# Will this change to a Trainium2 kernel pass its check?

The kernel runs 3 model parts in a row (gemma, jetmoe, whisper) on the 8 cores of one Trainium2 chip. It is written with Tile and Bass and kept as a source tree under src/, which a build step joins into one file. The check builds it, runs it in the instruction-level simulator with the race detector on, and compares the outputs with a reference. The source before the change passes.

## The change

~~~diff
--- a/src/common/exchange.py
+++ b/src/common/exchange.py
@@ -81,7 +81,7 @@
         self._sent()
         self.unread.append((lane, EVERY_PAIR, [src for _, src in every]))
         return Arrival(self, slot, EVERY_PAIR, [dst for dst, _ in every])
-    def root(self, place, src, landing, tracked=False, settle=False):
+    def root(self, place, src, landing, tracked=False):
         slot, lane, topology = self.arrivals.pop(0), None if tracked else self._lane(), self.net.topology
         self.unread_by_root += [] if tracked else [(lane, src)]
         for arm, rank in topology.arms(POOL):
@@ -93,9 +93,13 @@
             self.cc.remote_dma(
                 place(rank), src, remote_sem=slot, pid=root.pnc, routing_id=root.rid, dma_engine_mask=mask, **how
             )
-            for sent_on, source in self.unread_by_root if settle else ():
-                self.cc.wait_inc(sent_on, mask.bit_count(), acquire_for_writing=[source])
         self._sent()
+    def settle_root(self):
+        for arm, rank in self.net.topology.arms(POOL):
+            if rank:
+                count = self.net.topology.engines(arm, 0).bit_count()
+                for sent_on, source in self.unread_by_root:
+                    self.cc.wait_inc(sent_on, count, acquire_for_writing=[source])
     def _settle_oldest(self):
         lane, count, sources = self.unread.pop(0)
         self.cc.wait_inc(lane, count, acquire_for_writing=sources, block_collective=True)
--- a/src/common/plan.py
+++ b/src/common/plan.py
@@ -115,14 +115,14 @@
         "shared_rows": (6, 7),
         "gathered": (1, 2, 3, 4, 5, 7),
         "cut": ({"vector": 0, "scalar": 1}, {"vector": 2, "scalar": 3}, {"vector": 4}, {"scalar": 5}),
-        "turned": ((6, 7), (6, 7), (6, 7), (6, 7)),
-        "sums": ({"vector": 0, "scalar": 1}, {"vector": 2, "scalar": 3}, {"vector": 2}, {"scalar": 3}),
+        "turned": ((6, 7), (6, 7), (4, 5), (4, 5)),
+        "sums": ({"vector": 0, "scalar": 1}, {"vector": 2, "scalar": 3}, {"vector": 1}, {"scalar": 1}),
     },
     "whisper": {
-        "ln_rows": 5,
-        "b_qkv": 4,
-        "hT": (7, 5),
-        "x_own": 4,
+        "ln_rows": 3,
+        "b_qkv": 0,
+        "hT": (0, 2),
+        "x_own": 7,
         "qk": 6,
         "v": 7,
         "qkT": 5,
@@ -132,6 +132,8 @@
         "self_mix": 5,
         "memT": (0, 1),
         "kv": (2, 3, 4),
+        "memT_first": (0, 2),
+        "kv_first": (3, 4),
         "kv_last": (6, 7),
         "columns": (5, 6),
         "gram": 7,
--- a/src/jetmoe/combine.py
+++ b/src/jetmoe/combine.py
@@ -62,7 +62,7 @@
             return near[ts(rank % 2, OWN), rank // 2, :]
         return far[0][ts(rank - IN_SBUF[i], OWN), :]
     landing = [near[:], *(rows[:, :] for rows in far)]
-    k.ex.root(place, near[0:OWN, 0, :], landing, settle=i == len(BATCHES) - 1)
+    k.ex.root(place, near[0:OWN, 0, :], landing)
 def store(k, i):
     cols, n = batch_columns(i), IN_SBUF[i] * QOWN
     out = k.out[:, cols].rearrange("(b q) f -> b q f", b=TB)
--- a/src/jetmoe/down.py
+++ b/src/jetmoe/down.py
@@ -38,6 +38,11 @@
             mm = down_matmul(k, piece[:, ts(a * cols + c, P)], fb, blk)
             sems = [ends[blk]] if fb == NF - 1 and blk in ends else []
             p.signal(mm, *(sems + [p.freed] * ((a, c) == order[-1])))
+def windows(k, g, at, n):
+    if g < LAST:
+        return k.yw[:, at : at + n]
+    at -= k.yw.shape[1]
+    return k.yw_late[:, at : at + n]
 def cut_windows(k, p, g, name):
     if name not in CUT_BANKS[g]:
         return
@@ -47,13 +52,15 @@
     sums = SUMS.of_bank(k.bank[b], n)
     for c in range(N_CORES):
         src = sums[:, :, bass.ds(k.start_of[c], WIN)].rearrange("p a (u r) -> p a u r", u=2)
-        dst = k.yw[:, at : at + n, :, c, :]
+        dst = windows(k, g, at, n)[:, :, :, c, :]
         last = nc.vector.tensor_copy(dst, src) if name == "vector" else nc.scalar.copy(dst, src)
     last.then_inc(p.cut[g], 1)
 def turn_windows(k, p, g):
     nc, ident = k.nc, k.const.ident
     first, n = GROUPS[g]
-    nc.tensor.wait_ge(p.cut[g], len(CUT_BANKS[g]))
+    for other in range(N_GROUPS):
+        if other == g or other >= LAST and g >= LAST:
+            nc.tensor.wait_ge(p.cut[other], len(CUT_BANKS[other]))
     if g == 0:
         nc.tensor.wait_ge(p.sent, TB)
     elif TURN_BANKS[g] == TURN_BANKS[g - 1]:
@@ -61,7 +68,8 @@
     for u, b in enumerate(TURN_BANKS[g]):
         tb = k.bank[b][:].bitcast(BF16)
         for a in range(n):
-            mm = nc.tensor.transpose(tb[:, ts(a, P)], k.yw[:, first + a, u].rearrange("p s r -> p (s r)"), ident[:])
+            rows = windows(k, g, first + a, 1)[:, 0, u].rearrange("p s r -> p (s r)")
+            mm = nc.tensor.transpose(tb[:, ts(a, P)], rows, ident[:])
             p.signal(mm, *[p.turned[g]] * (a == n - 1))
 def copy_rows(k, p, g, name):
     u, width = ("vector", "scalar").index(name), GROUPS[g][1] * P
@@ -96,21 +104,21 @@
                 cut_windows(k, p, g, name)
                 copy_rows(k, p, g, name)
         k.nc.gpsimd.wait_ge(p.freed, SEND_BEHIND)
+def rest_section(k, p):
+    done = {(p.full[3], 1): [k.hid, k.bank[4], k.bank[5], *piece_slots(k, FIRST, len(DOWN))]}
+    with critical(k, "rest", done):
+        down_pieces(k, p, range(FIRST, len(DOWN)))
+def last_cuts_section(k, p):
+    with critical(k, "last_cuts", {(p.cut[2], 1): [k.bank[4], k.hT], (p.cut[3], 1): [k.bank[5], k.hT]}):
+        for name in ("vector", "scalar"):
+            for g in (2, 3):
+                cut_windows(k, p, g, name)
 def last_rows_section(k, p):
-    b = k.bank
-    done = {
-        (p.rows[3], 2): [k.y_send[LAST], k.yw, k.const.ident, b[6], b[7]],
-        (p.full[3], 1): [k.hid, *piece_slots(k, FIRST, len(DOWN))],
-        (p.cut[2], 1): [b[4]],
-        (p.cut[3], 1): [b[5]],
-    }
+    done = {(p.rows[3], 2): [k.y_send[LAST], k.hT, k.const.ident, k.bank[4], k.bank[5]]}
     with critical(k, "last_rows", done):
-        down_pieces(k, p, range(FIRST, len(DOWN)))
         for g in (2, 3):
             turn_windows(k, p, g)
         for name in ("vector", "scalar"):
             for g in (2, 3):
-                cut_windows(k, p, g, name)
-            for g in (2, 3):
                 copy_rows(k, p, g, name)
 
--- a/src/jetmoe/order.py
+++ b/src/jetmoe/order.py
@@ -8,7 +8,7 @@
     evacuate_gathered, evacuate_tile, gather_tile, norm_scale, slot_scales, slot_scales_prepare, sum_squares,
     transpose_tile,
 )
-from src.jetmoe.down import down_section, last_rows_section
+from src.jetmoe.down import down_section, last_cuts_section, last_rows_section, rest_section
 from src.jetmoe.loads import keep_own_rows, load_own_gates, load_shared
 from src.jetmoe.overflow import dense, load_flag, overflow_counts, overflow_flag, overflow_limits, overflow_product
 from src.jetmoe.plan import open_exchange, place_early, place_experts, place_routed, place_send, place_start
@@ -97,9 +97,13 @@
     k.map.free("sg", "hs_all")
     shared_rows_exchange(k)
     k.arrivals = [send_rows(k, i) for i in range(LAST)]
+def rest(k):
+    rest_section(k, k.p)
+    k.map.free(*(f"slot{i}" for i in range(RING)), "routed")
+def last_cuts(k):
+    last_cuts_section(k, k.p)
 def last_rows(k):
     last_rows_section(k, k.p)
-    k.map.free(*(f"slot{i}" for i in range(RING)), "routed")
     k.arrivals.append(send_rows(k, LAST))
 def collect_first(k):
     for i in range(LAST):
--- a/src/jetmoe/plan.py
+++ b/src/jetmoe/plan.py
@@ -2,7 +2,7 @@
 from src.common.ring import Ring
 from src.common.types import F32, I32, N_CORES, P
 from src.jetmoe.config import (
-    BATCHES, CAP, D, DSL, E, FSJ, FSL, IN_SBUF, ND, NF, N_BANKS, OWN, PIECE, RING, T, TB, batch_width,
+    BATCHES, CAP, D, DSL, E, FSJ, FSL, GROUPS, IN_SBUF, LAST, ND, NF, N_BANKS, OWN, PIECE, RING, T, TB, batch_width,
 )
 def place_gates(k):
     k.gates = k.map.tile("gates", "gates", [P, TB, E])
@@ -59,7 +59,10 @@
 def place_routed(k):
     k.map.free("xT")
     k.hid = k.map.tile("routed", "hid", [P, NF, CAP])
-    k.yw = k.map.tile("routed", "yw", [P, ND, 2, N_CORES, 16])
+    early = sum(GROUPS[LAST - 1])
+    k.yw = k.map.tile("routed", "yw", [P, early, 2, N_CORES, 16])
+    late = k.hT[:].rearrange("p j s -> p (j s)")[:, 0 : (ND - early) * 2 * N_CORES * 16]
+    k.yw_late = late.rearrange("p (a u c r) -> p a u c r", u=2, c=N_CORES, r=16)
 def place_send(k):
     k.map.free("shared")
     k.y_send = [k.map.tile("send", f"y_send{i}", [P, 2, batch_width(i)]) for i in range(len(BATCHES))]
--- a/src/schedule.py
+++ b/src/schedule.py
@@ -9,8 +9,8 @@
 from src.jetmoe.config import D as D_JETMOE, EARLY, LAST, OWN, RING, TB, batch_columns
 from src.jetmoe.loads import load_gates, load_ring, weight_pieces
 from src.jetmoe.order import (
-    begin_start, collect_first, end, fall_back, first_part, fourth_part, gate_projection, gather, last_rows, last_sums,
-    last_tiles, load_counts, rows, second_part, shared_tile, third_part, turn_half, up_projection,
+    begin_start, collect_first, end, fall_back, first_part, fourth_part, gate_projection, gather, last_cuts, last_rows,
+    last_sums, last_tiles, load_counts, rest, rows, second_part, shared_tile, third_part, turn_half, up_projection,
 )
 from src.jetmoe.plan import add_slots, place_gates, place_last_bank, place_ring
 from src.whisper.config import D as D_WHISPER
@@ -94,7 +94,7 @@
         sum_batch(j, i)
         hand_on(j, i)
     handed_on = j.last_sum
-    last_rows(j)
+    rest(j)
     spread_vectors(w)
     place_middle(w)
     load_second(w, handed_on)
@@ -102,15 +102,19 @@
     collect_first(j)
     background(w)
 def whisper(j, w):
+    def expert_layer_end():
+        last_sums(j)
+        end(j)
+        place_late(w)
     place_small(w)
-    first_norm(w, lambda: last_sums(j))
-    end(j)
-    place_late(w)
-    self_attention(w)
+    first_norm(w, lambda: last_cuts(j))
+    last_rows(j)
+    self_attention(w, expert_layer_end)
     first_residual(w)
     store(j, 0)
     queries(w)
     store(j, 1)
+    j.ex.settle_root()
     store(j, 2)
     cross_half(w)
     whisper_mlp(w)
--- a/src/whisper/cross_kv.py
+++ b/src/whisper/cross_kv.py
@@ -5,7 +5,7 @@
 from src.whisper.prologue import vector_units
 def transpose(k, f, half):
     def unit():
-        pt = k.map.bank("memT", [P, 5, P], BF16, turn=half)
+        pt = k.map.bank(k.mem_banks, [P, 5, P], BF16, turn=half)
         k.last = turn(k.nc, k.const.ident, [(pt[:, a, :], k.mem[f][:, 5 * half + a :: NK]) for a in range(5)])
         dst = k.memT[:, 5 * half : 5 * half + 5, ts(f, P)]
         return lambda: copy(k.nc, (DVE, ACT)[half], dst, pt[:])
@@ -60,7 +60,7 @@
 def reads(name, pending):
     return pending[0] == "T" and name[0] != "T" and pending[1] == name[1]
 def kv_units(k):
-    k.kv_banks, turns = "kv", count()
+    turns = count()
     def bank(shape):
         return k.map.bank(k.kv_banks, shape, turn=next(turns))
     units = vector_units(k, bank)
--- a/src/whisper/order.py
+++ b/src/whisper/order.py
@@ -26,25 +26,25 @@
     feature_columns(k, k.rowsA, k.lnA, k.map.bank("ln_rows", [P, NK, 2]))()
     qkv_bias(k)
 def background(k):
+    k.mem_banks, k.kv_banks = "memT_first", "kv_first"
     k.bg = Background(k, kv_units(k), reads)
     k.late = late_loads(k)
     k.middle = middle_loads(k)
 def first_norm(k, meanwhile):
     ln1_normalize(k)
-    k.bg.run("T00 T01")
-    k.warm(3, 4)
+    k.warm(4, 3)
     ln1_transpose(k)
+    k.warm(3, 3)
     meanwhile()
-    out = residual_columns(k)
     project_qkv(k, 0)
     project_qkv(k, 1)
-    out()
     evacuate_qk(k)
     swap_c(k)
     project_qkv(k, 2)
-def self_attention(k):
+def self_attention(k, meanwhile):
     run = k.bg.run
     self_transposes(k)
+    run("T00 T01")
     self_scores(k, 0)
     self_scores(k, 1)
     evacuate_v(k)
@@ -67,6 +67,9 @@
     k.warm(1, 4)
     self_mix_c(k)
     gather_mix_c(k)
+    residual_columns(k)()
+    meanwhile()
+    k.mem_banks, k.kv_banks = "memT", "kv"
     row_tables(k)
     clear_middle_head(k)
     run("K10 K11 T21")
~~~

## Review

The diff moves the last down pieces, cuts and turns of src/jetmoe/down.py into three sections and places yw_late in k.hT. The question is how the sections signal and which waits turn_windows and copy_rows make in the old source.

~~~text
$ cat -n src/jetmoe/down.py | sed -n '1,80p'
1	import concourse.bass as bass
2	from src.common.matmul import copy
3	from src.common.steps import critical, step
4	from src.common.types import ACT, BF16, DVE, N_CORES, P, ts
5	from src.jetmoe.config import (
6	    COMPLETE, CUT_BANKS, DOWN, DOWN_BANKS, GROUPS, LAST, NF, N_BANKS, N_GROUPS, N_PIECES, PER_BANK, SEND_BEHIND, SUMS, TB,
7	    TURN_BANKS, WIN, in_batch,
8	)
9	from src.jetmoe.routed import slots_matmul
10	from src.jetmoe.shared import shared_down_products, take_shared_rows
11	def down_place(blk):
12	    return next((b, blk - first) for b, (first, n) in enumerate(DOWN_BANKS) if first <= blk < first + n)
13	def down_matmul(k, w, fb, blk):
14	    b, slot = down_place(blk)
15	    return slots_matmul(
16	        k, SUMS.one(k.bank[b:], slot), w, k.hid[:, fb, :],
17	        first=fb == 0, start=fb == 0 and slot == 0, stop=fb == NF - 1,
18	    )
19	def down_order(n):
20	    _, rows, col, cols = DOWN[n]
21	    groups = [GROUPS[g] for g in range(N_GROUPS) if COMPLETE[g] == n]
22	    spans = [range(first - col, first - col + count) for first, count in groups] or [range(cols)]
23	    return [(a, c) for span in spans for a in range(rows) for c in span]
24	def see_hidden(k, p, banks):
25	    if banks > p.seen:
26	        k.nc.tensor.wait_ge(p.upped, banks)
27	        p.seen = banks
28	def down_pieces(k, p, pieces):
29	    for n in pieces:
30	        row, _, col, cols = DOWN[n]
31	        piece = k.ring.take(k.nc.tensor, 2 * N_PIECES + n)
32	        order = down_order(n)
33	        ends = {sum(GROUPS[g]) - 1: p.full[g] for g in range(N_GROUPS) if COMPLETE[g] == n}
34	        for a, c in order:
35	            fb, blk = row + a, col + c
36	            need = max(down_place(blk)[0], fb // PER_BANK) + 1
37	            see_hidden(k, p, need)
38	            mm = down_matmul(k, piece[:, ts(a * cols + c, P)], fb, blk)
39	            sems = [ends[blk]] if fb == NF - 1 and blk in ends else []
40	            p.signal(mm, *(sems + [p.freed] * ((a, c) == order[-1])))
41	def cut_windows(k, p, g, name):
42	    if name not in CUT_BANKS[g]:
43	        return
44	    nc, b = k.nc, CUT_BANKS[g][name]
45	    at, n = DOWN_BANKS[b]
46	    getattr(nc, name).wait_ge(p.full[g], 1)
47	    sums = SUMS.of_bank(k.bank[b], n)
48	    for c in range(N_CORES):
49	        src = sums[:, :, bass.ds(k.start_of[c], WIN)].rearrange("p a (u r) -> p a u r", u=2)
50	        dst = k.yw[:, at : at + n, :, c, :]
51	        last = nc.vector.tensor_copy(dst, src) if name == "vector" else nc.scalar.copy(dst, src)
52	    last.then_inc(p.cut[g], 1)
53	def turn_windows(k, p, g):
54	    nc, ident = k.nc, k.const.ident
55	    first, n = GROUPS[g]
56	    nc.tensor.wait_ge(p.cut[g], len(CUT_BANKS[g]))
57	    if g == 0:
58	        nc.tensor.wait_ge(p.sent, TB)
59	    elif TURN_BANKS[g] == TURN_BANKS[g - 1]:
60	        nc.tensor.wait_ge(p.rows[g - 1], 2)
61	    for u, b in enumerate(TURN_BANKS[g]):
62	        tb = k.bank[b][:].bitcast(BF16)
63	        for a in range(n):
64	            mm = nc.tensor.transpose(tb[:, ts(a, P)], k.yw[:, first + a, u].rearrange("p s r -> p (s r)"), ident[:])
65	            p.signal(mm, *[p.turned[g]] * (a == n - 1))
66	def copy_rows(k, p, g, name):
67	    u, width = ("vector", "scalar").index(name), GROUPS[g][1] * P
68	    i, at = in_batch(g)
69	    src, dst = k.bank[TURN_BANKS[g][u]][:].bitcast(BF16)[:, 0:width], k.y_send[i][:, u, at : at + width]
70	    step(getattr(k.nc, name), [(p.turned[g], u + 1)], lambda: copy(k.nc, (DVE, ACT)[u], dst, src), p.rows[g])
71	FIRST = COMPLETE[1] + 1
72	SHARED_BEHIND = {n: n - 1 for n in range(1, TB + 1)}
73	TURN_BEHIND = COMPLETE[0] + 2
74	def piece_slots(k, first, end):
75	    return k.ring.holding(2 * N_PIECES + first, 2 * N_PIECES + end)
76	def down_section(k, p):
77	    b = k.bank
78	    done = {
79	        (p.sent, TB): [k.s_send, k.hs_all, k.wsd],
80	        (p.rows[0], 2): [k.y_send[0], b[0], b[1]],
~~~

down.py lines 28 to 70 show cuts waiting on p.full, turns on p.cut, and, where turn banks repeat, on p.rows; which groups LAST covers was not shown. The names come from src/jetmoe/config.py by line 5. The question here is what DOWN_BANKS, GROUPS, LAST, COMPLETE, DOWN and BATCHES hold.

~~~text
$ cat -n src/jetmoe/config.py | sed -n '1,80p'
1	from src.common.matmul import Accumulators
2	from src.common.plan import BANKS
3	from src.common.types import EIGHT, N_CORES, P
4	T = 512
5	TB = T // P
6	D = 2048
7	ND = D // P
8	E = 8
9	F = 2816
10	NF = F // P
11	FS = 1408
12	FSL = FS // N_CORES
13	FSA, FSB = P, FSL - P
14	FSJ = FSL // 16
15	DSL = D // N_CORES
16	OWN = T // N_CORES
17	QOWN = OWN // TB
18	EPS = 1e-5
19	CAP = 168
20	WIN = 32
21	STRIDE = 170
22	PER_BANK = 3
23	SUMS = Accumulators(PER_BANK, CAP, STRIDE)
24	N_BANKS = 8
25	UNIT = 2048
26	PIECE = 2 * UNIT
27	N_PIECES = ND * F // PIECE
28	BLOCKS_PER_PIECE = PIECE // P
29	RING = 11
30	EARLY = 5
31	BLOCKS_BEFORE = 11
32	GROUPS = ((0, 6), (6, 4), (10, 3), (13, 3))
33	N_GROUPS = len(GROUPS)
34	DOWN_BANKS = ((0, 3), (3, 3), (6, 2), (8, 2), (10, 3), (13, 3))
35	CUT_BANKS, TURN_BANKS, SUM_BANKS = (BANKS["jetmoe"][name] for name in ("cut", "turned", "sums"))
36	BATCHES = ((0,), (1,), (2, 3))
37	LAST = 2
38	IN_SBUF = (2, 4, 8)
39	DOWN = (
40	    [(r, 2, 0, 16) for r in range(0, 10, 2)]
41	    + [(r, 4, 0, 6) for r in range(10, 22, 4)]
42	    + [(r, 6, 6, 4) for r in range(10, 22, 6)]
43	    + [(r, 4, 10, 6) for r in range(10, 22, 4)]
44	)
45	COMPLETE = (7, 9, 12, 12)
46	SEND_BEHIND = 2 * N_PIECES + COMPLETE[1]
47	def input_shard_spec():
48	    return {
49	        "w_gate": (EIGHT, None, None),
50	        "w_up": (EIGHT, None, None),
51	        "w_down": (EIGHT, None, None),
52	        "w_sg": (None, EIGHT),
53	        "w_su": (None, EIGHT),
54	        "w_sd": (None, EIGHT),
55	    }
56	def batch_columns(i):
57	    first, (last, n) = GROUPS[BATCHES[i][0]][0], GROUPS[BATCHES[i][-1]]
58	    return slice(first * P, (last + n) * P)
59	def batch_width(i):
60	    return batch_columns(i).stop - batch_columns(i).start
61	def in_batch(g):
62	    i = next(i for i, groups in enumerate(BATCHES) if g in groups)
63	    return i, GROUPS[g][0] * P - batch_columns(i).start
~~~

config.py lines 32 to 46 show LAST is 2, batch 2 is groups 2 and 3, bank 4 and bank 5 hold their blocks, both complete at piece 12. SUM_BANKS from line 35 changes to bank 1 in both last entries. The question is how src/jetmoe/combine.py, a hunk of the diff, uses those banks and the root exchange.

~~~text
$ cat -n src/jetmoe/combine.py | sed -n '1,80p'
1	from src.common.exchange import dealt
2	from src.common.handover import store_on_root
3	from src.common.matmul import copy, product, turn_out
4	from src.common.types import ACT, ALU, BF16, DVE, F32, P, SP, ts
5	from src.jetmoe.config import BATCHES, CAP, E, GROUPS, IN_SBUF, OWN, QOWN, SUM_BANKS, TB, WIN, batch_columns, in_batch
6	def owned_mask(k):
7	    k.mask_own = k.map.tile("route", "mask_own", [OWN, E], BF16)
8	    k.nc.vector.tensor_scalar(k.mask_own[:], k.gates_own[:], 0.0, None, ALU.not_equal)
9	def owned_products(k):
10	    for i, (lhsT, rhs) in enumerate(((k.own_before[:], k.total[:]), (k.lower[0:OWN, 0:OWN], k.mask_own[:]))):
11	        product(k.nc, k.route_ps[0:OWN, 32 + i * E : 32 + (i + 1) * E], lhsT, rhs)
12	def owned_positions(k):
13	    k.own_pos = k.map.tile("route", "own_pos", [OWN, 2, E], F32)
14	    copy(k.nc, DVE, k.own_pos[:].rearrange("m a e -> m (a e)"), k.route_ps[0:OWN, 32 : 32 + 2 * E])
15	def weigh_rows(k):
16	    nc, tile = k.nc, k.map.tile
17	    ext, loc, r1, weight = (tile("route", name, [OWN, E], F32) for name in ("ext", "loc", "r1", "weight"))
18	    nc.vector.tensor_scalar(ext[:], k.own_pos[:, 0, :], float(CAP - WIN), 0.0, ALU.subtract, ALU.max)
19	    nc.vector.tensor_tensor(loc[:], k.own_pos[:, 1, :], ext[:], ALU.add)
20	    nc.vector.scalar_tensor_tensor(r1[:], loc[:], 1.0, k.mask_own[:], ALU.add, ALU.mult)
21	    copy(nc, DVE, weight[:], k.gates_own[:])
22	    k.q = tile("route", "q", [OWN, 2, E, 16], BF16)
23	    index = k.iota1[0:OWN, 0:WIN].rearrange("p (u r) -> p u r", u=2)
24	    for e in range(E):
25	        nc.vector.tensor_scalar(
26	            k.q[:, :, e, :], index, r1[:, e : e + 1], weight[:, e : e + 1], ALU.is_equal, ALU.mult
27	        )
28	def weigh_turn(k):
29	    turn_out(k, "weigh", ACT, k.weigh[:], [k.q[:, u].rearrange("p e r -> p (e r)") for u in range(2)])
30	def send_rows(k, i):
31	    return k.ex.everyone(k.y_recv[i][:], k.y_send[i][:], tracked=i == 0, **dealt(2))
32	def sum_places(k, g):
33	    width, (_, at) = GROUPS[g][1] * P // len(SUM_BANKS[g]), in_batch(g)
34	    for n, (name, b) in enumerate(SUM_BANKS[g].items()):
35	        yield slice(at + n * width, at + (n + 1) * width), k.bank[b][0:OWN, 0:width], name
36	def start_sums(k, g):
37	    at = batch_columns(in_batch(g)[0]).start
38	    for cols, ob, _ in sum_places(k, g):
39	        sx = k.sx[:, at + cols.start : at + cols.stop]
40	        k.nc.tensor.matmul(ob, k.pair[:], sx, start=True, stop=False, skip_group_check=True)
41	def finish_sums(k, g):
42	    rows = k.y_recv[in_batch(g)[0]]
43	    for cols, ob, _ in sum_places(k, g):
44	        for u in range(2):
45	            k.nc.tensor.matmul(
46	                ob, k.weigh[:, u, :], rows[:, u, cols], start=False, stop=u == 1, skip_group_check=True
47	            )
48	def copy_sums(k, g):
49	    for cols, ob, name in sum_places(k, g):
50	        k.last_sum = copy(k.nc, DVE if name == "vector" else ACT, k.near[in_batch(g)[0]][0:OWN, 0, cols], ob)
51	def sum_batch(k, i):
52	    for g in BATCHES[i]:
53	        start_sums(k, g)
54	    k.arrivals[i].wait()
55	    for g in BATCHES[i]:
56	        finish_sums(k, g)
57	        copy_sums(k, g)
58	def collect(k, i):
59	    near, far = k.near[i], k.far[i]
60	    def place(rank):
61	        if rank < IN_SBUF[i]:
62	            return near[ts(rank % 2, OWN), rank // 2, :]
63	        return far[0][ts(rank - IN_SBUF[i], OWN), :]
64	    landing = [near[:], *(rows[:, :] for rows in far)]
65	    k.ex.root(place, near[0:OWN, 0, :], landing, settle=i == len(BATCHES) - 1)
66	def store(k, i):
67	    cols, n = batch_columns(i), IN_SBUF[i] * QOWN
68	    out = k.out[:, cols].rearrange("(b q) f -> b q f", b=TB)
69	    near = [(out[b, 0:n, :].rearrange("(a q) f -> q a f", q=2 * QOWN), k.near[i][b:P:TB, :, :]) for b in range(TB)]
70	    far = [(out[:, n:P, :], rows[:, :].rearrange("(q b) f -> b q f", b=TB)) for rows in k.far[i]]
71	    store_on_root(k, {SP: near + far})
~~~

combine.py lines 51 to 57 start sums of a whole batch before finishing any, and line 35 gives each group its SUM_BANKS bank at column 0. With groups 2 and 3 both on bank 1, the two starts could overlay. The question is whether last_sums of src/jetmoe/order.py, in the diff, goes through sum_batch or sums one group at a time.

~~~text
$ cat -n src/jetmoe/order.py | sed -n '70,135p'
70	    shared_tile(k, last - 1)
71	    slot_scales_prepare(k)
72	    turn_half(k, last, 1)
73	    slot_scales(k)
74	    evacuate_gathered(k, (ND - 1, *range(0, 4)))
75	    shared_products(k, last)
76	    evacuate_gathered(k, range(4, BLOCKS_BEFORE))
77	    for b in range(last):
78	        shared_turn(k, b, k.hs[b])
79	    keep_own_rows(k)
80	def fall_back(k):
81	    with k.tc.If(k.overflows > 0, label="dense"):
82	        dense(k)
83	def gate_projection(k, *hand_over):
84	    place_experts(k)
85	    k.p = Pipeline(k)
86	    open_exchange(k, *hand_over)
87	    gate_section(k, k.p)
88	def up_projection(k):
89	    arrivals = shared_gather(k)
90	    place_routed(k)
91	    up_section(k, k.p)
92	    for arrival in arrivals:
93	        arrival.wait()
94	    place_send(k)
95	def rows(k):
96	    down_section(k, k.p)
97	    k.map.free("sg", "hs_all")
98	    shared_rows_exchange(k)
99	    k.arrivals = [send_rows(k, i) for i in range(LAST)]
100	def last_rows(k):
101	    last_rows_section(k, k.p)
102	    k.map.free(*(f"slot{i}" for i in range(RING)), "routed")
103	    k.arrivals.append(send_rows(k, LAST))
104	def collect_first(k):
105	    for i in range(LAST):
106	        collect(k, i)
107	def last_sums(k):
108	    sum_batch(k, LAST)
109	    collect(k, LAST)
110	def end(k):
111	    k.ex.settle()
112	    k.map.free("rows", "early", "send", "arrive")
~~~

The bank entries for both groups of batch 2 are bank 1 in the changed plan, and the last hunk of order.py also moves the map.free of the ring slots and routed from last_rows to rest. The question is which lines in the whole of src/ call sum_batch, start_sums, finish_sums, copy_sums, sum_places, or read SUM_BANKS.

~~~text
$ grep -rnE 'sum_batch|start_sums|finish_sums|copy_sums|sum_places|SUM_BANKS|"sums"|in_batch\(|def last_sums' src
src/jetmoe/down.py:68:    i, at = in_batch(g)
src/jetmoe/config.py:35:CUT_BANKS, TURN_BANKS, SUM_BANKS = (BANKS["jetmoe"][name] for name in ("cut", "turned", "sums"))
src/jetmoe/config.py:61:def in_batch(g):
src/jetmoe/route.py:62:    sums = tile("route", "sums", [P, 2], F32)
src/jetmoe/order.py:4:    collect, owned_mask, owned_positions, owned_products, send_rows, sum_batch, weigh_rows, weigh_turn,
src/jetmoe/order.py:107:def last_sums(k):
src/jetmoe/order.py:108:    sum_batch(k, LAST)
src/jetmoe/combine.py:5:from src.jetmoe.config import BATCHES, CAP, E, GROUPS, IN_SBUF, OWN, QOWN, SUM_BANKS, TB, WIN, batch_columns, in_batch
src/jetmoe/combine.py:32:def sum_places(k, g):
src/jetmoe/combine.py:33:    width, (_, at) = GROUPS[g][1] * P // len(SUM_BANKS[g]), in_batch(g)
src/jetmoe/combine.py:34:    for n, (name, b) in enumerate(SUM_BANKS[g].items()):
src/jetmoe/combine.py:36:def start_sums(k, g):
src/jetmoe/combine.py:37:    at = batch_columns(in_batch(g)[0]).start
src/jetmoe/combine.py:38:    for cols, ob, _ in sum_places(k, g):
src/jetmoe/combine.py:41:def finish_sums(k, g):
src/jetmoe/combine.py:42:    rows = k.y_recv[in_batch(g)[0]]
src/jetmoe/combine.py:43:    for cols, ob, _ in sum_places(k, g):
src/jetmoe/combine.py:48:def copy_sums(k, g):
src/jetmoe/combine.py:49:    for cols, ob, name in sum_places(k, g):
src/jetmoe/combine.py:50:        k.last_sum = copy(k.nc, DVE if name == "vector" else ACT, k.near[in_batch(g)[0]][0:OWN, 0, cols], ob)
src/jetmoe/combine.py:51:def sum_batch(k, i):
src/jetmoe/combine.py:53:        start_sums(k, g)
src/jetmoe/combine.py:56:        finish_sums(k, g)
src/jetmoe/combine.py:57:        copy_sums(k, g)
src/schedule.py:8:from src.jetmoe.combine import store, sum_batch
src/schedule.py:94:        sum_batch(j, i)
src/common/plan.py:119:        "sums": ({"vector": 0, "scalar": 1}, {"vector": 2, "scalar": 3}, {"vector": 2}, {"scalar": 3}),
~~~

order.py line 108 has last_sums call sum_batch(LAST), so the overlay is reached. The hazards named are bank 1 shared by groups 2 and 3, whisper banks against live jetmoe banks, the hT lifetime under yw_late, and the later settle order. The plan.py hunk leads to src/common/plan.py, read from its first line.

~~~text
$ cat -n src/common/plan.py | sed -n '1,80p'
1	SBUF_BYTES = 212_832
2	BANK_BYTES = 2048
3	N_BANKS = 8
4	def _stack(base, sizes):
5	    spans = {}
6	    for name, size in sizes.items():
7	        spans[name] = (base, size)
8	        base += size
9	    return spans
10	def _end(spans, name):
11	    return sum(spans[name])
12	_GEMMA = _stack(
13	    0,
14	    {
15	        "hid0": 18432,
16	        "hid1": 18432,
17	        "hid2": 18432,
18	        "hid3": 18432,
19	        "wo": 9216,
20	        "h2": 18432,
21	        "wr": 9216,
22	        "w0": 24576,
23	        "w1": 24576,
24	        "w2": 24576,
25	        "work": 22400,
26	        "keep": 4288,
27	        "gates": 256,
28	    },
29	)
30	_ALL = {"const": (_end(_GEMMA, "gates"), 1568)}
31	_GEMMA["w1_down"] = (_GEMMA["w1"][0], 8064)
32	_GEMMA["rows"] = (_GEMMA["w2"][0], 18432)
33	_GEMMA["mine"] = (_end(_GEMMA, "rows"), 4736)
34	def _slots(*places):
35	    spans = [(_GEMMA[name][0] + offset + 8192 * i, 8192) for name, offset, count in places for i in range(count)]
36	    return {f"slot{i}": span for i, span in enumerate(spans)}
37	_JETMOE = {
38	    **_slots(("w1", 8064, 2), ("wr", 0, 1), ("hid0", 0, 2), ("hid1", 0, 2), ("hid2", 0, 2), ("hid3", 0, 2)),
39	    "shared": (_GEMMA["work"][0], 16896),
40	    "early": (_GEMMA["work"][0] + 16896, 5504),
41	    "gates": _GEMMA["gates"],
42	    "route": (_GEMMA["h2"][0], 4512),
43	    "hidden": (_GEMMA["h2"][0], 3200),
44	    "zeros": (_GEMMA["wr"][0] + 8192, 1024),
45	    "hs_all": (_GEMMA["hid3"][0] + 16384, 11264),
46	    "arrive": (_GEMMA["h2"][0], 8192),
47	    "near": (_GEMMA["h2"][0] + 8192, 10240),
48	    "xT": (_GEMMA["w0"][0], 16384),
49	    "routed": (_GEMMA["w0"][0], 16384),
50	    "rows": (_GEMMA["w0"][0] + 16384, 16256),
51	    "sg": (_GEMMA["rows"][0], 14784),
52	    "temp": (_GEMMA["mine"][0], 3584),
53	    "keep": _GEMMA["keep"],
54	    "send": (_GEMMA["work"][0], 8192),
55	    "dense_a": (_GEMMA["hid3"][0] + 16384, 11264),
56	    "dense_b": (_GEMMA["rows"][0], 11264),
57	    "dense_w": (_GEMMA["h2"][0], 18432),
58	}
59	def _on(name, offset, size):
60	    return (_JETMOE[name][0] + offset, size)
61	_WHISPER = {
62	    "x": (_end(_JETMOE, "temp"), 2560),
63	    "load1": _on("sg", 0, 18432),
64	    "load2": _on("hs_all", 0, 11264),
65	    "load3": _on("shared", 8192, 8704),
66	    "keep": _on("keep", 0, 4288),
67	    "temp": _on("temp", 0, 3584),
68	    "w_mid": _on("slot5", 0, 18432),
69	    "w_up": _on("slot7", 0, 18432),
70	    "w_down": _on("slot3", 0, 18432),
71	    "memT": _on("slot9", 0, 16384),
72	    "kv": _on("routed", 0, 16384),
73	    "land": _on("slot0", 0, 16384),
74	    "small": _on("slot2", 0, 8192),
75	    "residual": _on("early", 0, 5504),
76	    "late1": _on("rows", 0, 12288),
77	    "residual2": _on("rows", 12288, 3968),
78	    "late2": _on("arrive", 0, 8192),
79	}
80	PLAN = {"all": _ALL, "gemma": _GEMMA, "jetmoe": _JETMOE, "whisper": _WHISPER}
~~~

The same file holds the bank table that the diff edits. The question is which banks the whisper entries near lines 81 to 150 give to the steps that now run before last_rows and last_sums.

~~~text
$ cat -n src/common/plan.py | sed -n '81,155p'
81	BANKS = {
82	    "gemma": {
83	        "xT": (0, 1, 6),
84	        "k": 2,
85	        "v": 3,
86	        "q": (4, 5),
87	        "rot": 7,
88	        "scores": 6,
89	        "pT": 1,
90	        "mix": 7,
91	        "g_a2": 0,
92	        "g_m2": 2,
93	        "y": (2, 3),
94	        "row_y": 1,
95	        "row_x": 7,
96	        "row_z": 0,
97	        "sum_y": 0,
98	        "sum_x": 6,
99	        "sum_z": 0,
100	        "x1T": 0,
101	        "r2": 6,
102	        "w_gate": (4, 2),
103	        "w_up": (5, 3),
104	        "w_gate_section": (0, 2, 4),
105	        "w_up_section": (1, 3, 5),
106	        "y2": (6, 7),
107	    },
108	    "jetmoe": {
109	        "route": 5,
110	        "weigh": 4,
111	        "all": tuple(range(N_BANKS)),
112	        "x_turned": 6,
113	        "shared": 0,
114	        "shared_turned": 6,
115	        "shared_rows": (6, 7),
116	        "gathered": (1, 2, 3, 4, 5, 7),
117	        "cut": ({"vector": 0, "scalar": 1}, {"vector": 2, "scalar": 3}, {"vector": 4}, {"scalar": 5}),
118	        "turned": ((6, 7), (6, 7), (6, 7), (6, 7)),
119	        "sums": ({"vector": 0, "scalar": 1}, {"vector": 2, "scalar": 3}, {"vector": 2}, {"scalar": 3}),
120	    },
121	    "whisper": {
122	        "ln_rows": 5,
123	        "b_qkv": 4,
124	        "hT": (7, 5),
125	        "x_own": 4,
126	        "qk": 6,
127	        "v": 7,
128	        "qkT": 5,
129	        "qkcT": 7,
130	        "self_scores": (6, 5, 7),
131	        "self_pT": 6,
132	        "self_mix": 5,
133	        "memT": (0, 1),
134	        "kv": (2, 3, 4),
135	        "kv_last": (6, 7),
136	        "columns": (5, 6),
137	        "gram": 7,
138	        "cq_rows": 0,
139	        "cq_gb": 5,
140	        "cq": 7,
141	        "cqT": 7,
142	        "cqcT": 5,
143	        "cross_scores": (0, 3),
144	        "cross_pT": (0, 1, 3, 4),
145	        "norm": 0,
146	        "cross_mix": (2, 5),
147	        "upgb": 4,
148	        "x2T": 7,
149	        "up": (0, 1, 2, 3, 4),
150	        "spread3": 6,
151	        "down": (7, 5, 0),
152	        "reduce": 4,
153	    },
154	}
~~~

Grep showed sum_batch called at src/schedule.py line 94, and the diff edits that file. The question is what stands between the last rows and the last sums in the schedule.

~~~text
$ cat -n src/schedule.py | sed -n '50,125p'
50	    turn_half(j, 0, 0)
51	    last_share(g)
52	    gather(j, 0)
53	    output_columns(g, 2)
54	    turn_half(j, 0, 1)
55	    gather(j, 1)
56	    turn_half(j, 1, 0)
57	    output_columns(g, 3)
58	    load_counts(j)
59	    place_last_bank(j)
60	    turn_half(j, 1, 1)
61	    shared_tile(j, 0)
62	    gather(j, 2)
63	    turn_half(j, 2, 0)
64	    shared_tile(j, 1)
65	    turn_half(j, 2, 1)
66	    end_gemma(g)
67	def jetmoe(g, j, w):
68	    store_gemma(g, range(NT - 1))
69	    look_back(g.nc, [g.out_all[NT - 1]])
70	    add_slots(j, RING)
71	    load_ring(j, EARLY, RING)
72	    store_gemma(g, [NT - 1])
73	    last_tiles(j)
74	    g.map.free("rows")
75	    j.map.free("hidden")
76	    fall_back(j)
77	    j.map.free("keep", "temp")
78	    place_x(w)
79	    gate_projection(j, w.x_landing)
80	    load_ring(j, RING, None)
81	    up_projection(j)
82	def jetmoe_to_whisper(j, w):
83	    def hand_on(k, i):
84	        cols = batch_columns(i)
85	        n = min(cols.stop, D_WHISPER) - cols.start
86	        if n > 0:
87	            to_everyone(k.ex, w.x_landing, slice(cols.start, cols.start + n), k.near[i][0:OWN:TB, 0, 0:n])
88	    rows(j)
89	    place_first(w)
90	    load_first(w)
91	    w.warm = Warm(w, j.warm.zeros)
92	    before_x(w)
93	    for i in range(LAST):
94	        sum_batch(j, i)
95	        hand_on(j, i)
96	    handed_on = j.last_sum
97	    last_rows(j)
98	    spread_vectors(w)
99	    place_middle(w)
100	    load_second(w, handed_on)
101	    open_exchange(w)
102	    collect_first(j)
103	    background(w)
104	def whisper(j, w):
105	    place_small(w)
106	    first_norm(w, lambda: last_sums(j))
107	    end(j)
108	    place_late(w)
109	    self_attention(w)
110	    first_residual(w)
111	    store(j, 0)
112	    queries(w)
113	    store(j, 1)
114	    store(j, 2)
115	    cross_half(w)
116	    whisper_mlp(w)
117	def run_program(g, j, w):
118	    gemma(g, j)
119	    gemma_to_jetmoe(g, j)
120	    jetmoe(g, j, w)
121	    jetmoe_to_whisper(j, w)
122	    whisper(j, w)
~~~

yw_late lies over k.hT by the diff's src/jetmoe/plan.py hunk. The question is where hT of jetmoe is placed, freed and used.

~~~text
$ grep -rnE '\bhT\b|map\.free\(|def bank\(|\.bank = |place_last_bank' src
src/jetmoe/dispatch.py:8:    junk = k.hT[:].rearrange("p j s -> p (j s)")[:, 0:D]
src/jetmoe/dispatch.py:51:            k.hT[:, j, :], gather_place(k, j), k.gT[:, j : j + 1], k.slot_rstd[:], ALU.mult, ALU.mult
src/jetmoe/order.py:48:    k.map.free("route")
src/jetmoe/order.py:97:    k.map.free("sg", "hs_all")
src/jetmoe/order.py:102:    k.map.free(*(f"slot{i}" for i in range(RING)), "routed")
src/jetmoe/order.py:112:    k.map.free("rows", "early", "send", "arrive")
src/jetmoe/plan.py:40:    k.hT = m.tile("rows", "hT", [P, ND, CAP])
src/jetmoe/plan.py:46:    k.bank = [None, *(m.bank("all", [P, 512], turn=i) for i in range(1, N_BANKS))]
src/jetmoe/plan.py:47:def place_last_bank(k):
src/jetmoe/plan.py:60:    k.map.free("xT")
src/jetmoe/plan.py:64:    k.map.free("shared")
src/jetmoe/routed.py:37:                k, SUMS.one(k.bank, f), w, k.hT[:, j, :],
src/jetmoe/routed.py:70:    used = [k.hsT, k.hs_last, k.sg_last, k.rstd, k.const.ident, k.sg, k.hT, k.gT, k.slot_rstd, *k.bank]
src/jetmoe/routed.py:82:    done = {(p.started, 1): [k.hid, *k.bank, *slots], (p.upped, N_BANKS): [k.sg, k.hT]}
src/whisper/cross_kv.py:64:    def bank(shape):
src/whisper/plan.py:54:    k.hT = m.tile("small", "hT", [P, NK, T])
src/whisper/self_attn.py:12:    accumulate(k.nc, ps, [(k.hT[:, a, :], k.w_qkv[n][:, a, :]) for a in range(NK)])
src/whisper/layer_norm.py:20:    pt = k.map.bank("hT", [P, 6, T], BF16)
src/whisper/layer_norm.py:21:    pt2 = k.map.bank("hT", [P, 4, T], BF16, turn=1)
src/whisper/layer_norm.py:25:        affine(k.nc, DVE if a < 6 else ACT, k.hT[:, a, :], places[a], k.lnA[:, a, 0:1], k.lnA[:, a, 1:2])
src/schedule.py:15:from src.jetmoe.plan import add_slots, place_gates, place_last_bank, place_ring
src/schedule.py:59:    place_last_bank(j)
src/schedule.py:74:    g.map.free("rows")
src/schedule.py:75:    j.map.free("hidden")
src/schedule.py:77:    j.map.free("keep", "temp")
src/gemma/order_mlp.py:76:        k.map.free("work")
src/gemma/order_mlp.py:77:    k.map.free(f"hid{t}")
src/gemma/order_mlp.py:79:        k.map.free("wo", "w0", "w1_down")
src/gemma/order_mlp.py:84:    k.map.free("keep", "mine")
src/gemma/plan.py:67:        k.map.free(f"hid{t}")
src/gemma/loads.py:41:    k.map.free(f"w{g}")
src/gemma/loads.py:46:    k.map.free(old or region)
src/common/arena.py:33:    def bank(self, layer, bank, shape, dtype, name):
src/common/arena.py:49:    def bank(self, what, shape, dtype=F32, turn=0):
src/common/plan.py:124:        "hT": (7, 5),
~~~

The whisper entries that the plan.py hunk edits or adds name banks 0, 2, 3, 4 and 7, none of them bank 1; the unedited memT still names banks 0 and 1. Placement of jetmoe hT is region rows, freed in end at order.py line 112. The question is which tiles place_late places in src/whisper/plan.py, now that whisper steps stand ahead of it.

~~~text
$ cat -n src/whisper/plan.py | sed -n '30,109p'
30	    k.b_cvb = m.tile("keep", "b_cvb", [P, 320])
31	    k.own = m.tile("keep", "own", [80, 2, 7], F32)
32	    k.xb = m.tile("keep", "xb", [80, 2, T], F32)
33	    k.upGB = m.tile("keep", "upGB", [P, NM, 2], F32)
34	    k.xn = m.tile("temp", "xn", [T, D])
35	    k.qk = m.tile("temp", "qk", [T, 2, CW])
36	    k.v = m.tile("temp", "v", [T, CW])
37	def place_middle(k):
38	    m = k.map
39	    k.mem += [m.tile("w_mid", f"mem{f}", [P, D]) for f in (4, 5)]
40	    k.w_cq = m.tile("w_mid", "w_cq", [P, NK, CW])
41	    k.w_cv = [m.tile("w_mid", f"w_cv{n}", [P, 5, 320]) for n in range(2)]
42	    k.w_coO = m.tile("w_mid", "w_coO", [P, N_CORES, CW])
43	    k.w_up = m.tile("w_up", "w_up", [P, NK, UP])
44	    k.w_coC = m.tile("w_up", "w_coC", [64, 4, CW])
45	    k.b_up = m.tile("w_up", "b_up", [1, UP])
46	    k.w_down = m.tile("w_down", "w_down", [P, NM, D])
47	    k.P = [m.tile(region, f"P{j}", [120, 2 * HF]) for j, region in enumerate(("w_up", "w_down"))]
48	    k.memT = m.tile("memT", "memT", [P, NK, HF])
49	    k.kn = m.tile("kv", "kn", [P, 2 * HF])
50	    k.vn = m.tile("kv", "vn", [P, NF, 320])
51	    k.kco = m.tile("kv", "kco", [P, HF])
52	def place_small(k):
53	    m = k.map
54	    k.hT = m.tile("small", "hT", [P, NK, T])
55	    k.sP = m.tile("small", "sP", [T, 3, T])
56	    k.qkT = m.tile("small", "qkT", [P, 2, T])
57	    k.qkcT = m.tile("small", "qkcT", [64, 2, T])
58	    k.sPT = [m.tile("small", f"sPT{n}", [T, 2 - n, T]) for n in range(2)]
59	    k.mixO = m.tile("small", "mixO", [P, T])
60	    k.mixC = m.tile("small", "mixC", [32, T])
61	    k.s_mx, k.s_nm, k.s_sum, k.s_rl = (m.tile("small", "s_" + n, [T, 3], F32) for n in ("mx", "nm", "sum", "rl"))
62	    k.sel = m.tile("small", "sel", [120, 2, P])
63	    k.tok = m.tile("small", "tok", [120, 2, T])
64	    k.tokC = m.tile("small", "tokC", [120, TC])
65	def place_late(k):
66	    m = k.map
67	    k.PT = m.tile("late1", "PT", [P, 12, 240])
68	    k.cq_rows = m.tile("late1", "cq_rows", [2, 2, CW])
69	    k.row_of = m.tile("late1", "row_of", [2, 2, T])
70	    k.cq_gb = m.tile("late1", "cq_gb", [T, 2, CW], F32)
71	    k.cq = m.tile("late1", "cq", [T, CW])
72	    k.c_mx, k.c_nm, k.c_rl = (m.tile("late1", n, [120, 2], F32) for n in ("c_mx", "c_nm", "c_rl"))
73	    k.c_sum = m.tile("late1", "c_sum", [120, 3], F32)
74	    k.c_R = m.tile("late1", "c_R", [120, 2, T])
75	    k.c_RC = m.tile("late1", "c_RC", [120, TC])
76	    k.norm = m.tile("late1", "norm", [P, T + TC], F32)
77	    k.cmixO = m.tile("late1", "cmixO", [P, T])
78	    k.cmixC = m.tile("late1", "cmixC", [64, TC])
79	    k.res3 = m.tile("late1", "res3", [T, CW], F32)
80	    k.spread3 = m.tile("late2", "spread3", [P, 2, T], F32)
81	    k.diag3 = m.tile("late2", "diag3", [T, 2, 2, T])
82	    k.hid = m.tile("late2", "hid", [P, NM, T])
83	    k.pre = m.tile("late2", "pre", [P, NM, T], F32)
84	    k.y3 = m.tile("late2", "y3", [P, NK, T])
85	    k.yc = m.tile("late2", "yc", [T, CW])
86	def open_exchange(k):
87	    m = k.map
88	    k.kx = m.tile("kv", "kx", [P, HF])
89	    k.kcr = m.tile("kv", "kcr", [P, HF])
90	    k.vr = m.tile("kv", "vr", [P, NF, 192])
91	    k.vo = m.tile("kv", "vo", [P, NF, P])
92	    k.qkc_in = m.tile("land", "qkc_in", [T, 2, 32])
93	    k.cqc = m.tile("land", "cqc", [T, 64])
94	    k.MO = m.tile("land", "MO", [P, N_CORES, T])
95	    k.MC = m.tile("land", "MC", [P, 2, T])
96	    k.X1, k.X2 = (m.tile("land", n, [P, NK, T]) for n in ("X1", "X2"))
97	    k.CO = m.tile("land", "CO", [P, N_CORES, T])
98	    k.CM = m.tile("land", "CM", [64, N_CORES, TC])
99	    k.ST1, k.ST2 = (m.tile("land", n, [T, N_CORES, 2], F32) for n in ("ST1", "ST2"))
100	    k.Y3 = m.tile("land", "Y3", [P, NK * T])
101	    k.OUT = m.tile("land", "OUT", [T, N_CORES, CW])
102	    k.landing = [k.qkc_in, k.cqc, k.MO, k.MC, k.X1, k.kx, k.kcr, k.vr, k.vo, k.CO, k.CM, k.X2, k.ST1, k.ST2, k.Y3]
103	    k.ex = k.net.open([*k.landing, k.OUT], sends=19, lanes=1, ledger=True)
~~~

The settle hunk splits the root waits out of root. The question is what root and settle of src/common/exchange.py count.

~~~text
$ cat -n src/common/exchange.py | sed -n '40,119p'
40	        slots = list(self.cc.sems)[n - sends - lanes :]
41	        self.arrivals, self.lanes = slots[:sends], slots[sends:]
42	        self.unread = []
43	        self.unread_by_root = []
44	    @property
45	    def last_send(self):
46	        return self.cc.last_trigger
47	    def _sent(self):
48	        if self.block is not None:
49	            self.block.__exit__(None, None, None)
50	            self.block = None
51	    def _lane(self):
52	        if self.ledger:
53	            return self.lanes[0]
54	        lane = self.lanes.pop(0)
55	        self.lanes.append(lane)
56	        while any(u[0] is lane for u in self.unread):
57	            self._settle_oldest()
58	        return lane
59	    def everyone(self, dst, src, tracked=False, **pattern):
60	        slot, how = self.arrivals.pop(0), {}
61	        if not tracked:
62	            lane = how["local_sem"] = self._lane()
63	            self.unread.append((lane, self.nc.gpsimd.remote_dma_broadcast_local_sem_inc, [src]))
64	        count = self.cc.remote_dma_broadcast_einops(dst, src, remote_sem=slot, **how, **pattern)
65	        self._sent()
66	        return Arrival(self, slot, count, [dst])
67	    def both(self, piece):
68	        return self.swap(lambda parity: [(flip, [piece(parity)]) for flip in (1, 0)])
69	    def swap(self, moves):
70	        slot, lane, topology = self.arrivals.pop(0), self._lane(), self.net.topology
71	        for arm, rank in topology.arms(POOL):
72	            chosen, transfers = moves(rank % 2), []
73	            for n, (flip, pieces) in enumerate(chosen):
74	                peer = topology.peer(arm, rank ^ flip).pa
75	                to = [([src], [bass.Dst(dst, rid=peer.rid, pnc=peer.pnc, write_sem=slot.sem)]) for dst, src in pieces]
76	                mask = topology.share(arm, rank ^ flip, n, len(chosen))
77	                copy = dict(pieces=to, alu_op=bass.HOSTGEN_ALU_COPY)
78	                transfers.append(bass.RemoteDMATransfer(dma_engine_mask=mask, **copy))
79	            self.cc.remote_dma_fused(transfers, local_sem=lane)
80	        every = [piece for parity in range(2) for _, pieces in moves(parity) for piece in pieces]
81	        self._sent()
82	        self.unread.append((lane, EVERY_PAIR, [src for _, src in every]))
83	        return Arrival(self, slot, EVERY_PAIR, [dst for dst, _ in every])
84	    def root(self, place, src, landing, tracked=False, settle=False):
85	        slot, lane, topology = self.arrivals.pop(0), None if tracked else self._lane(), self.net.topology
86	        self.unread_by_root += [] if tracked else [(lane, src)]
87	        for arm, rank in topology.arms(POOL):
88	            if not rank:
89	                self.cc.wait_inc(slot, topology.root_increments, acquire=landing)
90	                continue
91	            root, mask = topology.peer(arm, 0).pa, topology.engines(arm, 0)
92	            how = {} if tracked else {"local_sem": lane}
93	            self.cc.remote_dma(
94	                place(rank), src, remote_sem=slot, pid=root.pnc, routing_id=root.rid, dma_engine_mask=mask, **how
95	            )
96	            for sent_on, source in self.unread_by_root if settle else ():
97	                self.cc.wait_inc(sent_on, mask.bit_count(), acquire_for_writing=[source])
98	        self._sent()
99	    def _settle_oldest(self):
100	        lane, count, sources = self.unread.pop(0)
101	        self.cc.wait_inc(lane, count, acquire_for_writing=sources, block_collective=True)
102	    def release(self, tile):
103	        name = tile[:].tensor.name
104	        while any(src.tensor.name == name for u in self.unread for src in u[2]):
105	            self._settle_oldest()
106	    def settle(self):
107	        if self.ledger:
108	            total, sources = sum(u[1] for u in self.unread), [src for u in self.unread for src in u[2]]
109	            self.unread = [(self.lanes[0], total, sources)]
110	        while self.unread:
111	            self._settle_oldest()
~~~

Self attention through gather_mix_c now runs ahead of the last sums by the diffs of src/whisper/order.py and src/schedule.py. The question is which whisper calls stand before the place where the diff inserts meanwhile.

~~~text
$ cat -n src/whisper/order.py | sed -n '20,99p'
20	)
21	def before_x(k):
22	    k.nc.scalar.preload_act_table_set("natural_log_exp_and_others")
23	    constants(k)
24	    core_registers(k)
25	def spread_vectors(k):
26	    feature_columns(k, k.rowsA, k.lnA, k.map.bank("ln_rows", [P, NK, 2]))()
27	    qkv_bias(k)
28	def background(k):
29	    k.bg = Background(k, kv_units(k), reads)
30	    k.late = late_loads(k)
31	    k.middle = middle_loads(k)
32	def first_norm(k, meanwhile):
33	    ln1_normalize(k)
34	    k.bg.run("T00 T01")
35	    k.warm(3, 4)
36	    ln1_transpose(k)
37	    meanwhile()
38	    out = residual_columns(k)
39	    project_qkv(k, 0)
40	    project_qkv(k, 1)
41	    out()
42	    evacuate_qk(k)
43	    swap_c(k)
44	    project_qkv(k, 2)
45	def self_attention(k):
46	    run = k.bg.run
47	    self_transposes(k)
48	    self_scores(k, 0)
49	    self_scores(k, 1)
50	    evacuate_v(k)
51	    run("k_bias K00a K01a")
52	    k.warm(2, 0)
53	    self_softmax(k, 0)
54	    self_softmax(k, 1)
55	    self_mix_transpose(k, (0, 1))
56	    k.warm(1, 0)
57	    self_mix_o(k)
58	    gather_mix_o(k)
59	    run("K00b")
60	    self_transposes_c(k)
61	    run("T10")
62	    self_scores(k, 2)
63	    run("T11")
64	    self_softmax(k, 2)
65	    run("K01b T20")
66	    self_mix_transpose(k, (2,))
67	    k.warm(1, 4)
68	    self_mix_c(k)
69	    gather_mix_c(k)
70	    row_tables(k)
71	    clear_middle_head(k)
72	    run("K10 K11 T21")
73	    k.stream.behind(k.middle[0], k.last)
74	def first_residual(k):
75	    run = k.bg.run
76	    run("M0 own K20")
77	    k.res1 = residual(k, "residual", k.xb, 4, 0, "res1")
78	    o_projection(k, lambda: run("K21 T30"), lambda: run("T31"))
79	def queries(k):
80	    bg = k.bg
81	    bg.run("norms K30")
82	    k.stream.behind(k.middle[1], k.last)
83	    bg.run("T40 K31")
84	    fold_cq(k)
85	    bg.loads += k.late
86	    bg.run("T41 M2")
87	    spread_cq(k)
88	    bg.run("K40")
89	    swap_k(k, 0, 4)
90	    bg.run("T50 T51 K41")
91	    cross_q(k)
92	    bg.run("K50 K51 M4 v_bias", load=False)
93	    swap_cq(k)
94	    cross_q_tiles(k)
95	    bg.settle()
96	    swap_k(k, 4, 6)
97	    k.kv_banks = "kv_last"
98	    k.res2 = residual(k, "residual2", k.x1f, 5, 2, "res2", more=6)
99	def value(k, f, load=True):
~~~

place_late makes late1 and late2 tiles (plan.py lines 65 to 85), none of which the calls of self_attention at order.py lines 46 to 69 name; their bodies were not read. exchange.py lines 84 to 111 did not show whether lanes kept for the root stay free of other increments. The question for the check is whether the shared bank 1 gives wrong values.

## Verdict

1. The change cuts the last down work into rest, last_cuts and last_rows, lays yw_late over k.hT, moves last_sums into self_attention, and puts the sums of groups 2 and 3 both in bank 1.
2. Before, plan.py line 119 gave group 2 bank 2 and group 3 bank 3, so both sums could be open together.
3. Batch 2 is groups (2, 3) (config.py line 36). Each has 3 blocks, width 384 (line 32). sum_places (combine.py line 35) gives each k.bank[1][0:OWN, 0:384]: the same bytes.
4. sum_batch (combine.py lines 51 to 57) calls start_sums for both groups first. The start=True matmul of group 3 overwrites that of group 2. finish_sums(2) then adds onto the shared rows of group 3, and copy_sums stores that. finish_sums(3) adds onto the same bytes with start=False, so group 3 also holds the routed rows of group 2. order.py line 108 reaches this.
5. Turns into banks 4 and 5: the new loop waits for p.cut[2] and p.cut[3] before either turn, and for group 3 the repeated banks wait on p.rows[2] (down.py line 60). That point is closed.
6. hT is in region rows (jetmoe plan.py line 40), freed in end (order.py line 112), after last_rows. That point is closed.
7. Open: lane counts between settle and settle_root, and whisper step bodies before place_late. Both weigh less than step 4, which is certain if the kernel runs.

Forecast: wrong values.

## The check

~~~text
tile_stack_gemma_jetmoe_whisper_b.py: 50 modules, 3264 lines
Relative error of output 0 in the simulator: 7.878e-03
Relative error of output 1 in the simulator: 6.039e-01
Relative error of output 2 in the simulator: 1.002e-02
E   AssertionError: relative error 6.039081e-01 > 2e-2 in output 1
E   assert 0.6039081090640962 < 0.02
1 failed
~~~

## Finding the cause

The output answers the question with wrong values: output 1 is off by 0.604, outputs 0 and 2 are within 2e-2. This fits the shared bank 1 of combine.py lines 51 to 57. The question is whether starting group 3 after the copy of group 2 brings output 1 back within the limit.

Output 1 has a relative error of 0.604, with no race or read message in the printed output. The change to line 119 of src/common/plan.py puts the sums of groups 2 and 3 into bank 1. sum_places in src/jetmoe/combine.py line 35 gives both the bytes k.bank[1][0:OWN, 0:384]. sum_batch, lines 51 to 57, starts both groups before it finishes one, so the start=True matmul of group 3 overwrites the shared rows of group 2. finish_sums(2) adds to the rows of group 3 and copy_sums(2) stores the mixture. finish_sums(3) then adds with start=False on top of it. Both column ranges of batch 2 come out wrong. The two widths of 384 F32 values take 1536 bytes each, more than one bank of 2048 bytes together.

~~~diff
--- a/src/jetmoe/combine.py
+++ b/src/jetmoe/combine.py
@@ -49,10 +49,11 @@
     for cols, ob, name in sum_places(k, g):
         k.last_sum = copy(k.nc, DVE if name == "vector" else ACT, k.near[in_batch(g)[0]][0:OWN, 0, cols], ob)
 def sum_batch(k, i):
-    for g in BATCHES[i]:
-        start_sums(k, g)
+    start_sums(k, BATCHES[i][0])
     k.arrivals[i].wait()
     for g in BATCHES[i]:
+        if g != BATCHES[i][0]:
+            start_sums(k, g)
         finish_sums(k, g)
         copy_sums(k, g)
 def collect(k, i):
~~~

The kernel likely builds and passes: the sum of group 3 starts in bank 1 after the copy of group 2 has read it, and output 1 should fall to about 1e-2. The lane counts of settle_root remain the likely place of any other failure.

~~~text
tile_stack_gemma_jetmoe_whisper_b.py: 50 modules, 3265 lines
Relative error of output 0 in the simulator: 7.878e-03
Relative error of output 1 in the simulator: 8.921e-03
Relative error of output 2 in the simulator: 1.002e-02
1 passed
~~~

The fix was run again with one part left out at a time (lines of the changed kernel):
- src/jetmoe/combine.py:52: needed; without it: E   AssertionError: relative error 5.952040e-01 > 2e-2 in output 1
- src/jetmoe/combine.py:56: needed; without it: E   AssertionError: relative error 6.038164e-01 > 2e-2 in output 1

## Why

The change to "sums" in src/common/plan.py gives groups 2 and 3 the same bank 1, and sum_places in src/jetmoe/combine.py gives each of them columns 0 to 384 of k.bank[1]. sum_batch, which the change left as it was, starts both groups before it finishes either, so the start=True matmul of group 3 overwrites the start of group 2, and group 3 later adds onto the finished sum of group 2. The check reported a relative error of 0.604 in output 1. Starting group 3 after the copy of group 2 brought it to 8.921e-03, and the check passed; with line 52 or line 56 left out it failed again at about 0.6. In these runs, sums started together in the same bytes failed, while separate banks, or one group copied before the next started, held.

Read before the verdict: src/jetmoe/down.py:1-80, src/jetmoe/config.py:1-80, src/jetmoe/combine.py:1-80, src/jetmoe/order.py:70-135, src/common/plan.py:1-80, src/common/plan.py:81-155, src/schedule.py:50-125, src/whisper/plan.py:30-109, src/common/exchange.py:40-119, src/whisper/order.py:20-99.
